# Will this change to a Trainium2 kernel pass its check?

The kernel runs 3 model parts in a row (gemma1b, dsv2, olmo1) on the 8 cores of one Trainium2 chip. It is written with Tile and Bass and kept as a source tree under src/, which a build step joins into one file. The check builds it, runs it in the instruction-level simulator with the race detector on, and compares the outputs with a reference. The source before the change passes.

## The change

~~~diff
--- a/src/schedule.py
+++ b/src/schedule.py
@@ -108,24 +108,25 @@
         d_latent.run(env, d)
         r.gather(3, d.lat[:])
         nc.scalar.preload_act_table_set(GELU)
-        g_ffn.lift_piece(env, g, 4, 7)
-        nc.scalar.preload_act_table_set(LOG_EXP)
+        g_ffn.lift_piece(env, g, 4, 5)
         d_keys.pack(env, d)
         d_queries.run(env, d)
         stream.gate()
         stream.batch(*lifts)
         d_keys.run(env, d)
+    nc.scalar.preload_act_table_set(LOG_EXP)
     d_scores.run(env, d)
     d_mix.run(env, d)
 def dsv2_out(env, d, g, o):
     with Round(env.tc, [d.sums[:], d.hall20[:], d.hall21[:], g.sumsb[:]]) as r:
         r.scatter(0, d.part[:])
+        env.nc.scalar.preload_act_table_set(GELU)
+        g_ffn.lift_piece(env, g, 5, 7)
+        env.nc.scalar.preload_act_table_set(LOG_EXP)
         g_ffn.lower_piece(env, g, 0, 9)
         r.scatter(3, g.partb[:])
         d_attn_out.run(env, d)
-        env.stream.gate()
         d_ffn.prepare_lower(env, d)
-        env.stream.batch(d_layer.lower_loads(env, d)[0])
         r.gather(1, d.h0[:])
         r.gather(2, d.h1[:])
         g_fold.run(env, g, second=True)
@@ -133,7 +134,7 @@
     d_ffn.pack(env, d)
     d_ffn.lift(env, d)
     env.stream.gate()
-    env.stream.batch(*d_layer.lower_loads(env, d)[1:])
+    env.stream.batch(*d_layer.lower_loads(env, d))
     env.stream.batch(*o_layer.loads(env, o)["k"])
     d_ffn.pack_more(env, d)
     d_ffn.lift_piece(env, d, 0, 1)
~~~

## Review

The diff moves the part (5, 7) of g_ffn.lift_piece from the function right ahead of dsv2_out in src/schedule.py into dsv2_out, and delays a stream batch of lower_loads past a gate. What stands around the hunks in src/schedule.py, and which tiles, gates and rounds surround the moved calls?

~~~text
$ cat -n src/schedule.py | sed -n '75,154p'
75	        g_scores.run(env, g)
76	        g_mix.run(env, g)
77	        r.scatter(2, g.yhead[:])
78	        g_attn_out.run(env, g)
79	        stream.gate()
80	        stream.batch(lifts[2])
81	        r.gather(3, g.h20[:])
82	        r.gather(4, g.h21[:])
83	        setup.fill_rest(nc, env.lanes, env.arena, env.c, t)
84	def gemma_ffn(env, g, d):
85	    stream = env.stream
86	    stream.gate(ahead=True)
87	    stream.run(g_layer.lower_loads(env, g))
88	    more = d_layer.attention_loads(env, d)
89	    stream.batch(more["w_kv"])
90	    stream.batch(more["w_q"])
91	    d_ffn.prepare(env, d)
92	    g_ffn.first(env, g)
93	def dsv2_attention(env, d, g, o):
94	    nc, tc, stream = env.nc, env.tc, env.stream
95	    lifts = d_layer.lift_loads(env, d)
96	    with Round(tc, [g.sumsa[:], d.hall0[:], d.hall1[:], d.latall[:]]) as r:
97	        r.scatter(0, g.parta[:])
98	        d_layer.pack(env, d)
99	        g_ffn.lift_piece(env, g, 0, 4)
100	        nc.scalar.preload_act_table_set(LOG_EXP)
101	        g_fold.run(env, g, second=False)
102	        stream.gate()
103	        more = d_layer.attention_loads(env, d)
104	        stream.batch(more["w_lift"], *more["w_o"])
105	        d_entry.run(env, d)
106	        r.gather(1, d.h0[:])
107	        r.gather(2, d.h1[:])
108	        d_latent.run(env, d)
109	        r.gather(3, d.lat[:])
110	        nc.scalar.preload_act_table_set(GELU)
111	        g_ffn.lift_piece(env, g, 4, 7)
112	        nc.scalar.preload_act_table_set(LOG_EXP)
113	        d_keys.pack(env, d)
114	        d_queries.run(env, d)
115	        stream.gate()
116	        stream.batch(*lifts)
117	        d_keys.run(env, d)
118	    d_scores.run(env, d)
119	    d_mix.run(env, d)
120	def dsv2_out(env, d, g, o):
121	    with Round(env.tc, [d.sums[:], d.hall20[:], d.hall21[:], g.sumsb[:]]) as r:
122	        r.scatter(0, d.part[:])
123	        g_ffn.lower_piece(env, g, 0, 9)
124	        r.scatter(3, g.partb[:])
125	        d_attn_out.run(env, d)
126	        env.stream.gate()
127	        d_ffn.prepare_lower(env, d)
128	        env.stream.batch(d_layer.lower_loads(env, d)[0])
129	        r.gather(1, d.h0[:])
130	        r.gather(2, d.h1[:])
131	        g_fold.run(env, g, second=True)
132	def dsv2_ffn(env, d, o):
133	    d_ffn.pack(env, d)
134	    d_ffn.lift(env, d)
135	    env.stream.gate()
136	    env.stream.batch(*d_layer.lower_loads(env, d)[1:])
137	    env.stream.batch(*o_layer.loads(env, o)["k"])
138	    d_ffn.pack_more(env, d)
139	    d_ffn.lift_piece(env, d, 0, 1)
140	    d_ffn.lower(env, d)
141	def tail(env, g, d, o, outs):
142	    nc, tc, stream = env.nc, env.tc, env.stream
143	    y0, y1, y2 = g_output.buffer(env), d_output.buffers(env), o_output.buffer(env)
144	    into = [d.sumsa[:], o.hall[:], o.mixall[:], d.sumsb0[:], d.sumsb1[:], o.res[:], y0[:], y1[0][:], y1[1][:], y2[:]]
145	    with Round(tc, into) as r:
146	        r.scatter(0, d.parta[:])
147	        d_ffn.lift_piece(env, d, 1, 3)
148	        nc.scalar.preload_act_table_set(LOG_EXP)
149	        g_output.rows(env, g)
150	        d_fold.first(env, d)
151	        stream.gate()
152	        more = o_layer.loads(env, o)
153	        stream.batch(*more["qkv"])
154	        stream.batch(*more["v"])
~~~

src/schedule.py shows lift piece 5 to 7 moved from line 111, before the gate at 115 and batch(*lifts) at 116, to after line 122; the gate at 126 disappears. Which definitions do lift_piece, lower_piece, lower_loads, gate and prepare_lower of the diff have in src/?

~~~text
$ grep -rnE 'def (lift_piece|lower_piece|lower_loads|lift_loads|gate|batch|run|prepare_lower|prepare|lower|pack_more)\(|class Stream|lift_piece|prepare_lower' src
src/olmo1/mix.py:4:def run(env, m):
src/olmo1/cache.py:3:def run(env, m, chunk, banks=(0, 1, 2)):
src/olmo1/token.py:3:def run(env, m):
src/olmo1/entry.py:4:def run(env, m, x):
src/gemma1b/mix.py:4:def run(env, m):
src/gemma1b/queries.py:4:def run(env, m):
src/gemma1b/layer.py:7:def lift_loads(env, m):
src/gemma1b/layer.py:9:def lower_loads(env, m):
src/gemma1b/fold.py:4:def run(env, m, second):
src/gemma1b/ffn.py:27:def lift_piece(env, m, first, last):
src/gemma1b/ffn.py:31:def lower_piece(env, m, first, last):
src/gemma1b/scores.py:5:def run(env, m):
src/gemma1b/attn_out.py:4:def run(env, m):
src/gemma1b/entry.py:28:def run(env, m):
src/gemma1b/keys.py:4:def run(env, m):
src/schedule.py:36:def run(tc, ins, outs, stack):
src/schedule.py:99:        g_ffn.lift_piece(env, g, 0, 4)
src/schedule.py:111:        g_ffn.lift_piece(env, g, 4, 7)
src/schedule.py:127:        d_ffn.prepare_lower(env, d)
src/schedule.py:139:    d_ffn.lift_piece(env, d, 0, 1)
src/schedule.py:147:        d_ffn.lift_piece(env, d, 1, 3)
src/schedule.py:164:            d_ffn.lift_piece(env, d, tile, tile + 1)
src/common/stream.py:1:class Stream:
src/common/stream.py:10:    def gate(self, ahead=False):
src/common/stream.py:12:    def batch(self, *loads):
src/common/stream.py:22:    def run(self, batches):
src/common/ffn.py:34:def lower(nc, s, banks, outs, depth, down, hidden, ready, out, columns, view):
src/dsv2/latent.py:4:def run(env, m):
src/dsv2/mix.py:4:def run(env, m):
src/dsv2/queries.py:3:def run(env, m):
src/dsv2/layer.py:15:def lift_loads(env, m):
src/dsv2/layer.py:18:def lower_loads(env, m):
src/dsv2/ffn.py:5:def prepare(env, m):
src/dsv2/ffn.py:8:def prepare_lower(env, m):
src/dsv2/ffn.py:33:def lower(env, m):
src/dsv2/ffn.py:42:def pack_more(env, m):
src/dsv2/ffn.py:48:def lift_piece(env, m, first, last):
src/dsv2/ffn.py:52:def lower_piece(env, m, first, last):
src/dsv2/scores.py:3:def run(env, m):
src/dsv2/attn_out.py:4:def run(env, m):
(42 lines in all)
~~~

The definitions lie in src/gemma1b/ffn.py:27 and 31, src/dsv2/layer.py:15 and 18, src/dsv2/ffn.py:8 and 48, src/common/stream.py:10 and 12. Which tiles and banks does g_ffn.lift_piece at src/gemma1b/ffn.py:27 read and write?

~~~text
$ cat -n src/gemma1b/ffn.py | sed -n '1,60p'
1	from src.common import ffn
2	from src.common.consts import ACT
3	from src.gemma1b.config import FIRST, HIDDEN_TILES, OWN, SPLIT, TILES
4	TILES_ROWS = [(i, rows) for i, (_, rows) in enumerate(HIDDEN_TILES)]
5	AT = [at for at, _ in HIDDEN_TILES]
6	ROWS = [rows for _, rows in HIDDEN_TILES]
7	def _lift(nc, s, m, banks, tiles, hid, a, z, split=0, tick=None):
8	    return ffn.lift(
9	        nc, s, banks, tiles, TILES,
10	        lambda i, k: m.gate[:, k, AT[i] : AT[i] + ROWS[i]],
11	        lambda i, k: m.up[:, k, AT[i] : AT[i] + ROWS[i]],
12	        lambda k: m.hall0[:, :, k, a:z] if k < SPLIT else m.hall1[:, :, k - SPLIT, a:z],
13	        ACT.Gelu_apprx_tanh, lambda i: m.act[:, i, :], lambda i: hid[: ROWS[i], i, :], 8 * (z - a), split, tick,
14	    )
15	def _lower(nc, s, m, banks, outs, hid, part, ready, columns):
16	    ffn.lower(
17	        nc, s, banks, outs, len(ROWS),
18	        lambda n, k: m.down[: ROWS[k], k, 128 * n : 128 * n + 128],
19	        lambda k: hid[: ROWS[k], k, :], ready,
20	        lambda n: part[:, :, n, :], columns, lambda bank: bank.rearrange("p (c t) -> p c t", c=8),
21	    )
22	def first(env, m):
23	    nc, b = env.nc, env.banks
24	    with env.lanes.section("gemma.ffn", [m.hall0, m.hall1, m.gate, m.up, m.down, m.act, m.hida, m.parta, *b[:7]]) as s:
25	        ready = _lift(nc, s, m, b[0:6], TILES_ROWS, m.hida, 0, FIRST, SPLIT, env.stream.tick)
26	        _lower(nc, s, m, b[3:7], range(TILES), m.hida, m.parta, ready, 8 * FIRST)
27	def lift_piece(env, m, first, last):
28	    nc, lanes, b = env.nc, env.lanes, env.banks
29	    with lanes.section("gemma.lift", [m.hall0, m.hall1, m.gate, m.up, m.act, m.hidb, *b[: min(3, last - first)]]) as s:
30	        _lift(nc, s, m, b[0:3], TILES_ROWS[first:last], m.hidb, FIRST, OWN)
31	def lower_piece(env, m, first, last):
32	    nc, lanes, b = env.nc, env.lanes, env.banks
33	    with lanes.section("gemma.lower", [m.hidb, m.down, m.partb, *b[3 : 3 + min(3, last - first)]]) as s:
34	        _lower(nc, s, m, b[3:6], range(first, last), m.hidb, m.partb, (), 8 * (OWN - FIRST))
~~~

The list of definitions put Stream at src/common/stream.py:1 with gate at line 10 and batch at line 12. What does a gate record, and on which engine does a batch wait for it?

~~~text
$ cat -n src/common/stream.py | sed -n '1,50p'
1	class Stream:
2	    DEPTH = 8
3	    def __init__(self, tc):
4	        self.tc, self.turn = tc, 0
5	        self.sems = [tc.alloc_semaphore(f"stream{i}") for i in range(self.DEPTH)]
6	        self.pace, self.ticks, self.need = tc.alloc_semaphore("pace"), 0, 0
7	    def tick(self):
8	        self.tc.nc.tensor.nop().then_inc(self.pace, 1)
9	        self.ticks += 1
10	    def gate(self, ahead=False):
11	        self.need = self.ticks + ahead
12	    def batch(self, *loads):
13	        sem = self.sems[self.turn % self.DEPTH]
14	        tensors = list({id(load[0]): load[0] for load in loads}.values())
15	        with self.tc.tile_critical(name=f"load{self.turn}", done={(sem, 16 * len(loads)): [t[:] for t in tensors]}):
16	            if self.need:
17	                self.tc.nc.sync.wait_ge(self.pace, self.need)
18	                self.need = 0
19	            for tensor, source, *dst in loads:
20	                self.tc.nc.sync.dma_start(dst[0] if dst else tensor[:], source).then_inc(sem, 16)
21	        self.turn += 1
22	    def run(self, batches):
23	        for loads in batches:
24	            self.batch(*loads)
25	def pieces(tensor, source, cuts, dst=None):
26	    dst = tensor[:] if dst is None else dst
27	    edges = [0, *cuts, source.shape[1]]
28	    return [(tensor, source[:, a:z, :], dst[:, a:z, :]) for a, z in zip(edges, edges[1:])]
~~~

Lines 27-30 of src/gemma1b/ffn.py show that a lift piece covers hall0, hall1, gate, up, act, hidb and banks from b[0]; src/common/stream.py shows a gate is a pace count that Sync waits on before loads. Which tiles do the dsv2 loads fill, from src/dsv2/layer.py:15 and 18?

~~~text
$ cat -n src/dsv2/layer.py | sed -n '1,50p'
1	from src.common.stream import pieces
2	def rows(env, name):
3	    return env.ins["dsv2_" + name].rearrange("(k p) n -> p k n", p=128)
4	def attention_loads(env, m):
5	    loads = {name: (w, rows(env, name)) for w, name in ((m.wkv, "w_kv"), (m.wq, "w_q"), (m.lift, "w_lift"))}
6	    loads["w_o"] = pieces(m.wo, rows(env, "w_o"), (1,))
7	    return loads
8	def pack(env, m):
9	    nc = env.nc
10	    with env.lanes.section("dsv2.pack", [m.wq, m.wkv, m.wqr, m.wkr]) as s:
11	        kv = m.wkv[:, :, 512:576].unsqueeze(2).to_broadcast([128, 16, 2, 64])
12	        s.pool.up(nc.gpsimd.tensor_copy(m.wkr[:].rearrange("p k (r e) -> p k r e", r=2), kv))
13	        q = m.wq[:].rearrange("p k (h e) -> p k h e", h=2)[:, :, :, 128:192]
14	        s.pool.up(nc.gpsimd.tensor_copy(m.wqr[:].rearrange("p k (h e) -> p k h e", h=2), q))
15	def lift_loads(env, m):
16	    body = lambda t: t[:, : 16 * 684].rearrange("p (k n) -> p k n", k=16)
17	    return [*pieces(m.gate, rows(env, "w_gate"), (4, 8, 12), body(m.gate)), (m.up, rows(env, "w_up"), body(m.up))]
18	def lower_loads(env, m):
19	    down = env.ins["dsv2_w_down"]
20	    body = down[:640, :].rearrange("(k p) n -> p k n", p=128)
21	    return [*pieces(m.down, body, (2,), m.down[:, :5, :]), (m.down, down[640:, :], m.down[:44, 5, :])]
~~~

Lines 15-21 of src/dsv2/layer.py show lifts filling d.gate and d.up, and the lower loads filling d.down in three transfers. The layout is still unseen. At which offsets does src/gemma1b/plan.py place gate, hall0, act, hidb and down?

~~~text
$ grep -rnE 'gate|hidb|hall0|hall1|\bup\b ?=|\bact\b|down|\bpartb?\b|wkr|wqr|sumsb' src/gemma1b/plan.py
7:    "gate": (W + 22080, [128, 9, 864], BF16),
9:    "down": (W + 53184, [128, 7, 1152], BF16),
42:    "hall0": (A + 32800, [128, 8, 5, 48], BF16),
43:    "hall1": (A + 36640, [128, 8, 4, 48], BF16),
44:    "act": (A, [128, 3, 256], F32),
46:    "hidb": (A + 52096, [128, 7, 128], BF16),
48:    "partb": (A, [128, 8, 9, 16], BF16),
50:    "sumsb": (A + 49792, [128, 8, 9, 16], BF16),
~~~

src/gemma1b/plan.py gives gate at W+22080, hall0 at A+32800 to A+36640 (8*5*48*2 = 3840 bytes), hall1 from A+36640 for 8*4*48*2 = 3072 bytes to A+39712, act at A. What does the sibling src/dsv2/plan.py, the home of the tiles d.part and d.h0 of the hunks, place on these ranges?

~~~text
$ cat -n src/dsv2/plan.py | sed -n '1,75p'
1	from src.common.arena import BF16, F32, WEIGHT as W, WORK as A
2	TABLE = {
3	    "wkv": (W + 69312, [128, 16, 576], BF16),
4	    "wq": (W + 87744, [128, 16, 384], BF16),
5	    "wqr": (W + 100032, [128, 16, 128], BF16),
6	    "lift": (W + 104128, [128, 4, 512], BF16),
7	    "wo": (W + 108224, [128, 2, 2048], BF16),
8	    "gate": (W + 116416, [128, 11040], BF16),
9	    "up": (W, [128, 11040], BF16),
10	    "down": (W + 22080, [128, 6, 2048], BF16),
11	    "wkr": (A + 25152, [128, 16, 128], BF16),
12	    "hall0": (W + 138496, [128, 8, 8, 32], BF16),
13	    "hall1": (W + 142592, [128, 8, 8, 32], BF16),
14	    "xg": (A + 13280, [128, 16, 32], F32),
15	    "sq": (A + 15328, [128, 16, 32], BF16),
16	    "lv": (A + 13280, [128, 4, 256], BF16),
17	    "h0": (A + 16352, [128, 8, 32], BF16),
18	    "h1": (A + 16864, [128, 8, 32], BF16),
19	    "rs": (A + 17376, [128, 32], F32),
20	    "lat": (A + 17504, [128, 5, 32], BF16),
21	    "latg": (A + 17824, [128, 4, 32], F32),
22	    "lsq": (A + 18336, [128, 4, 32], BF16),
23	    "lrs": (A + 18592, [128, 32], F32),
24	    "mix": (A + 18720, [128, 2, 256], BF16),
25	    "latall": (A + 29920, [128, 8, 5, 32], BF16),
26	    "q": (A + 32480, [128, 3, 256], BF16),
27	    "kn": (A + 34016, [128, 2, 256], BF16),
28	    "kr": (A + 35040, [128, 2, 256], BF16),
29	    "v": (A + 36064, [128, 2, 256], BF16),
30	    "t": (A + 47008, [128, 2, 256], F32),
31	    "sm": (W + 146688, [128, 4, 256], F32),
32	    "st": (A + 53888, [128, 16], F32),
33	    "p": (W + 138496, [128, 4, 256], BF16),
34	    "inv": (W + 140544, [128, 2, 256], F32),
35	    "pt": (W + 144640, [128, 2, 2, 256], BF16),
36	    "part": (A + 37088, [128, 8, 16, 32], BF16),
37	    "sums": (A + 22848, [128, 8, 16, 32], BF16),
38	    "x1": (A + 32480, [128, 16, 32], F32),
39	    "hall20": (A + 3328, [128, 8, 8, 32], BF16),
40	    "hall21": (A + 7424, [128, 8, 8, 32], BF16),
41	    "ha0": (A + 17504, [128, 8, 48], BF16),
42	    "ha1": (A + 18272, [128, 8, 48], BF16),
43	    "hb": (A + 37088, [128, 16, 208], BF16),
44	    "act": (A + 34560, [128, 3, 208], F32),
45	    "hida": (A + 19744, [128, 6, 48], BF16),
46	    "hidb": (A, [128, 6, 208], BF16),
47	    "parta": (A + 23232, [128, 8, 16, 6], BF16),
48	    "sumsa": (A + 24768, [128, 8, 16, 6], BF16),
49	    "partb0": (A + 37920, [128, 8, 8, 26], BF16),
50	    "partb1": (A + 41248, [128, 8, 8, 26], BF16),
51	    "sumsb0": (A + 44576, [128, 8, 8, 26], BF16),
52	    "sumsb1": (A + 47904, [128, 8, 8, 26], BF16),
53	    "y1t": (A + 51232, [128, 16, 32], BF16),
54	    "nat0": (A + 23232, [128, 1024], BF16),
55	    "nat1": (A + 20736, [128, 1024], BF16),
56	}
~~~

Overlap: d.q starts at A+32480 and takes 3*256*2 = 1536 bytes to A+34016, past the start A+32800 of g.hall0; d.kn, d.kr, d.v and d.part at 27-29 and 36 cover the rest of hall0 and hall1. Three hazards are named: hall0/hall1 against these tiles, g.gate/g.up against d.down at W+22080, and banks b[0:2] against the scatter round. How does src/common/arena.py, imported at line 1, free and place a tile?

~~~text
$ cat -n src/common/arena.py | sed -n '1,60p'
1	from types import SimpleNamespace
2	from concourse import mybir
3	BF16, F32 = mybir.dt.bfloat16, mybir.dt.float32
4	CONST, WORK, WEIGHT, END = 0, 7936, 62016, 212800
5	class Arena:
6	    def __init__(self, nc, stack):
7	        self.nc = nc
8	        self.base = -(-nc.sbuf_base // 64) * 64
9	        self.slab = stack.enter_context(nc.sbuf_tensor("arena", [128, END // 4], F32, align_bytes=64))
10	        assert nc.sbuf_base - self.base >= END, (nc.sbuf_base, self.base)
11	        self.banks = [stack.enter_context(nc.psum_tensor(f"bank{i}", [128, 512], F32)) for i in range(8)]
12	    def lay(self, prefix, table):
13	        out = {}
14	        for name, (at, shape, dtype) in table.items():
15	            size = 2 if dtype == BF16 else 4
16	            for n in shape[1:]:
17	                size *= n
18	            assert at % 32 == 0 and at + size <= END, (prefix, name, at, size)
19	            out[name] = self.nc.alloc_sbuf_tensor_at(f"{prefix}_{name}", shape, dtype, offset=self.base + at)
20	        return SimpleNamespace(**out)
21	def half(bank):
22	    return bank[:, :].bitcast(BF16)
~~~

src/common/arena.py line 19 lays every tile at a fixed address, so nothing there holds d.q back while g.hall0 is still to be read. d_queries.run at line 114 of src/schedule.py now stands ahead of the moved pieces. Which lines of src/dsv2/queries.py, listed at its line 3, write d.q, which engine does so and under which section?

~~~text
$ cat -n src/dsv2/queries.py | sed -n '1,45p'
1	from src.common.consts import ACT, ALU
2	from src.dsv2.config import SCALE, SPLIT, TILES
3	def run(env, m):
4	    nc, lanes, c, b = env.nc, env.lanes, env.c, env.banks
5	    with lanes.section("dsv2.queries", [m.hall0, m.hall1, m.wq, m.wqr, m.q, m.t, c.turn32, c.cos2, c.sin2, *b[:4]]) as s:
6	        pe, act, dve = s.pe, s.act, s.dve
7	        wide, order = (lambda ap: ap.rearrange("p (c j) -> p c j", c=8)), (lambda ap: ap.rearrange("p (j c) -> p c j", c=8))
8	        full = {}
9	        for i, hall in enumerate((m.hall0, m.hall1)):
10	            for n in (2, 0, 1):
11	                for j in range(SPLIT):
12	                    k = SPLIT * i + j
13	                    w = m.wqr[:, k, :] if n == 2 else m.wq[:, k, 192 * n : 192 * n + 128]
14	                    last = nc.tensor.matmul(b[n][:, :256], w, hall[:, :, j, :], start=k == 0, stop=k == TILES - 1)
15	                if i:
16	                    full[n] = pe.up(last)
17	                elif n == 2:
18	                    env.stream.tick()
19	        for n in (2, 0, 1):
20	            nc.scalar.wait_ge(pe.sem, full[n])
21	            got = act.up(nc.scalar.activation(m.q[:, n, :], b[n][:, :256], ACT.Copy, scale=SCALE))
22	            if n == 2:
23	                nc.tensor.wait_ge(act.sem, got)
24	                swapped = pe.up(nc.tensor.matmul(b[3][:, :256], c.turn32[:, :], m.q[:, 2, :], start=True, stop=True))
25	                nc.vector.wait_ge(act.sem, got)
26	                dve.up(nc.vector.tensor_tensor(wide(m.t[:, 0, :]), wide(m.q[:, 2, :]), order(c.cos2[:]), ALU.mult))
27	                nc.vector.wait_ge(pe.sem, swapped)
28	                t = dve.up(nc.vector.tensor_tensor(wide(m.t[:, 1, :]), wide(b[3][:, :256]), order(c.sin2[:]), ALU.mult))
29	                nc.vector.wait_ge(dve.sem, t)
30	                dve.up(nc.vector.tensor_tensor(m.q[:, 2, :], m.t[:, 0, :], m.t[:, 1, :], ALU.add))
~~~

Line 21 of src/dsv2/queries.py has Scalar write d.q and line 30 has Vector write d.q[:, 2], both over g.hall0, in section dsv2.queries that lists m.q. What decides is whether a section orders by tile name or by address, and whether a later read of an overwritten tile is reported. Where does lib/concourse speak of stale or aliased memory?

~~~text
$ grep -rnE 'stale|[Uu]ninit|owner|was overwritten|clobber|another tensor|released tile|alias' lib/concourse
(library or docs, not printed)
~~~

The grep in lib/concourse pointed to the alias pair and alias hazard counters at lib/concourse/tile_rust.pyi:1074-1076, among 430 lines, and did not show whether a late read is reported. How do the docs pages treat overlapping fixed addresses: are accesses ordered by address, and is a read of another tensor's bytes an error of the simulator?

~~~text
$ grep -rnE 'alloc_sbuf_tensor_at|same bytes|overlapping (tensors|addresses|bytes|ranges|memory)|overwritten|other tensor|another tensor|different tensor|uninitiali|unwritten' docs
(library or docs, not printed)
~~~

The docs grep did not show a report for a late read; it pointed to 02-tile.md lines 154, 160 and 323, of which line 154 treats two tensors that alloc_sbuf_tensor_at placed on shared bytes under different names as aliases. What exact rule do the lines from 148 on give for a read of an alias after another tensor's write?

~~~text
$ cat -n docs/trainium-docs/programming-models/02-tile.md | sed -n '146,182p'
(library or docs, not printed)
~~~

Line 154 of 02-tile.md, in its part on sections with done=, says that Tile takes two tensors laid by alloc_sbuf_tensor_at on shared bytes under different names as aliases and, in code that no section holds and where a section begins or ends, orders accesses to them as it does overlapping accesses to one tensor, so the hall0 overlap is ordered but not protected. The lines from 146 to 182 did not say whether the simulator reports the late read. Which result does the check of the changed kernel give?

## Verdict

1. The change moves g_ffn.lift_piece for pieces 5 and 6 from src/schedule.py:111 to behind line 122, so behind d_queries.run (114). It also drops the gate at 126 and joins the lower loads at 136.
2. src/gemma1b/ffn.py:29 lists g.hall0 and g.hall1 in each piece, and line 12 reads them. src/gemma1b/plan.py places hall0 at A+32800 to A+36640 and hall1 from there to A+39712.
3. src/dsv2/plan.py:26-29 places q, kn, kr and v from A+32480 to A+37088, and line 36 places part at A+37088. src/dsv2/queries.py:21 has Scalar write d.q on A+32480 to A+34016, over the head of hall0. Before, every piece preceded these writes. Now two pieces follow them.
4. Arena.lay (src/common/arena.py:19) uses fixed addresses. By line 154 of the Tile page, accesses to tensors that alloc_sbuf_tensor_at laid on shared bytes under different names are ordered where a section begins or ends, so a race is unlikely, but the order is the wrong one: the lift multiplies bytes of d.q. This weighs most and likely fires.
5. d.down at W+22080 shares bytes with g.gate. Its loads now follow the moved pieces in the source, and the alias rule orders them.
6. Open: the banks b[0:2] and the gate count at 135. Their sections were not all read. Both weigh less. The name likely is a bad read, as hall0's bytes are then another tensor's.

Forecast: bad read.

## The check

~~~text
tile_stack_gemma1b_dsv2_olmo1.py: 49 modules, 1626 lines
E   concourse.bass_interp.WorkerFailure: Worker process crashed during simulation: 1 (exit code 1), 2 (exit code 1), 3 (exit code 1), 4 (exit code 1), 5 (exit code 1), 6 (exit code 1), 7 (exit code 1), 8 (exit code 1)
E   Worker 1 raised RuntimeError: Attempt to read data for sbuf tensor timed_kernel/gemma_hall0_151 (id: 64) accessed memory that's potentially conflicting with
E     - timed_kernel/dsv2_q_186 (debug: Some(OpDebugInfo(OpDebugInfoData { op_name: None, tensorizer_id: None, filename: Some("tile_stack_gemma1b_dsv2_olmo1.py"), lineno: Some(22), bass_funcname: Some("common_arena__Arena.lay"), kernel_name: Some("test_tile_stack_gemma1b_dsv2_olmo1:timed_kernel"), 
E     - timed_kernel/dsv2_kn_187 (debug: Some(OpDebugInfo(OpDebugInfoData { op_name: None, tensorizer_id: None, filename: Some("tile_stack_gemma1b_dsv2_olmo1.py"), lineno: Some(22), bass_funcname: Some("common_arena__Arena.lay"), kernel_name: Some("test_tile_stack_gemma1b_dsv2_olmo1:timed_kernel"), 
E     - timed_kernel/dsv2_kr_188 (debug: Some(OpDebugInfo(OpDebugInfoData { op_name: None, tensorizer_id: None, filename: Some("tile_stack_gemma1b_dsv2_olmo1.py"), lineno: Some(22), bass_funcname: Some("common_arena__Arena.lay"), kernel_name: Some("test_tile_stack_gemma1b_dsv2_olmo1:timed_kernel"), 
E     - timed_kernel/dsv2_v_189 (debug: Some(OpDebugInfo(OpDebugInfoData { op_name: None, tensorizer_id: None, filename: Some("tile_stack_gemma1b_dsv2_olmo1.py"), lineno: Some(22), bass_funcname: Some("common_arena__Arena.lay"), kernel_name: Some("test_tile_stack_gemma1b_dsv2_olmo1:timed_kernel"), 
E    [len(self.mem_ids) = 174]
E   caused by RuntimeError: in instruction I-1635: OpDebugInfo(OpDebugInfoData { op_name: None, tensorizer_id: None, filename: Some("tile_stack_gemma1b_dsv2_olmo1.py"), lineno: Some(200), bass_funcname: Some("common_ffn__lift.<locals>.products"), kernel_name: Some("test_tile_stack_gemma1b_dsv2_olmo1:timed_kernel"), 
E   (The other workers' errors are in this exception's `raised`, and on stderr.)
1 failed
~~~

## Finding the cause

The check names gemma_hall0 read in common_ffn lift after dsv2_q, dsv2_kn, dsv2_kr and dsv2_v lay on its bytes, which settles the first hazard as the cause. Another home for one of the two sides would keep them apart. Which tiles does src/gemma1b/plan.py, which holds hall0 at line 42, place elsewhere on the arena?

~~~text
$ cat -n src/gemma1b/plan.py | sed -n '1,60p'
1	from src.common.arena import BF16, F32, WEIGHT as W, WORK as A
2	TABLE = {
3	    "wk": (W, [128, 9, 256], BF16),
4	    "wv": (W + 4608, [128, 9, 256], BF16),
5	    "wq": (W + 9216, [128, 9, 256], BF16),
6	    "wo": (W + 13824, [128, 2, 1152], BF16),
7	    "gate": (W + 22080, [128, 9, 864], BF16),
8	    "up": (W + 37632, [128, 9, 864], BF16),
9	    "down": (W + 53184, [128, 7, 1152], BF16),
10	    "xo": (A, [128, 1152], BF16),
11	    "xt": (A + 2304, [128, 9, 48], F32),
12	    "sq": (A + 4032, [128, 9, 48], BF16),
13	    "xg": (A + 4896, [128, 9, 48], F32),
14	    "rs": (A + 49600, [128, 48], F32),
15	    "kprod": (A + 6624, [128, 4, 48], F32),
16	    "ksq": (A + 7392, [128, 2, 48], BF16),
17	    "krs": (A + 7584, [128, 48], F32),
18	    "kvo": (A + 7776, [128, 4, 48], BF16),
19	    "kvall": (A + 8160, [128, 8, 4, 48], BF16),
20	    "hmine": (A + 11232, [128, 8, 9, 24], BF16),
21	    "hq": (A + 39712, [128, 8, 9, 24], BF16),
22	    "vt": (A + 47008, [128, 2, 384], BF16),
23	    "v": (A + 43168, [128, 3, 256], BF16),
24	    "qprod": (A + 15168, [128, 4, 192], F32),
25	    "qsq": (A + 18240, [128, 2, 192], BF16),
26	    "qrs": (A + 19008, [128, 192], F32),
27	    "qt": (A + 19776, [128, 2, 192], BF16),
28	    "sm": (A + 20544, [128, 2, 384], F32),
29	    "p": (A + 23616, [128, 2, 384], BF16),
30	    "inv": (A + 25152, [128, 192], F32),
31	    "qraw": (A + 25920, [128, 2, 192], F32),
32	    "kraw": (A + 27456, [128, 2, 48], F32),
33	    "pt": (A + 28224, [128, 3, 192], BF16),
34	    "st": (A + 29376, [128, 16], F32),
35	    "mix": (A + 29440, [128, 2, 192], BF16),
36	    "yhead": (A + 15168, [128, 8, 9, 24], BF16),
37	    "ysums": (A + 49792, [128, 8, 9, 24], BF16),
38	    "t": (A + 30208, [128, 9, 48], F32),
39	    "h20": (A + 31936, [128, 5, 48], BF16),
40	    "h21": (A + 32416, [128, 4, 48], BF16),
41	    "x1": (A + 45280, [128, 9, 48], F32),
42	    "hall0": (A + 32800, [128, 8, 5, 48], BF16),
43	    "hall1": (A + 36640, [128, 8, 4, 48], BF16),
44	    "act": (A, [128, 3, 256], F32),
45	    "hida": (A + 3072, [128, 7, 256], BF16),
46	    "hidb": (A + 52096, [128, 7, 128], BF16),
47	    "parta": (A + 6912, [128, 8, 9, 32], BF16),
48	    "partb": (A, [128, 8, 9, 16], BF16),
49	    "sumsa": (A + 20544, [128, 8, 9, 32], BF16),
50	    "sumsb": (A + 49792, [128, 8, 9, 16], BF16),
51	    "fold": (A + 11520, [128, 9, 32], F32),
52	    "fsq": (A + 12672, [128, 9, 32], BF16),
53	    "nat": (A + 26304, [128, 1152], BF16),
54	}
~~~

src/gemma1b/plan.py lists no free 6912 bytes beside hall0 and hall1 in WORK, so moving d.q, d.kn, d.kr, d.v and d.part looks easier; d.wkv at W+69312 (16*576*2 = 18432 bytes, to W+87744) is a candidate. Which sections of src/dsv2 still use wkv, q, kn, kr, v, part or x1, and where is each last used?

~~~text
$ grep -rnE 'm\.(wkv|q|kn|kr|v|part|x1)\b' src/dsv2
src/dsv2/latent.py:6:    uses = [m.h0, m.h1, m.wkv, m.wkr, m.lat, m.latg, m.lsq, m.lrs, c.ones, c.gain, c.eps, b[5], b[6]]
src/dsv2/latent.py:11:                w = m.wkv[:, k, 128 * n : 128 * n + 128] if n < L else m.wkr[:, k, :]
src/dsv2/mix.py:6:    with env.lanes.section("dsv2.mix", [m.v, m.pt, m.inv, m.mix, m.wo, m.part, c.ones, *b[:7]]) as s:
src/dsv2/mix.py:13:                last = nc.tensor.matmul(b[h][:, :256], m.v[:, k, 128 * h : 128 * h + 128], m.pt[:, h, k, :], start=k == 0, stop=k == 1)
src/dsv2/mix.py:25:            lambda n: m.part[:, :, n, :], 256, lambda bank: bank.rearrange("p (c t) -> p c t", c=8),
src/dsv2/queries.py:5:    with lanes.section("dsv2.queries", [m.hall0, m.hall1, m.wq, m.wqr, m.q, m.t, c.turn32, c.cos2, c.sin2, *b[:4]]) as s:
src/dsv2/queries.py:21:            got = act.up(nc.scalar.activation(m.q[:, n, :], b[n][:, :256], ACT.Copy, scale=SCALE))
src/dsv2/queries.py:24:                swapped = pe.up(nc.tensor.matmul(b[3][:, :256], c.turn32[:, :], m.q[:, 2, :], start=True, stop=True))
src/dsv2/queries.py:26:                dve.up(nc.vector.tensor_tensor(wide(m.t[:, 0, :]), wide(m.q[:, 2, :]), order(c.cos2[:]), ALU.mult))
src/dsv2/queries.py:30:                dve.up(nc.vector.tensor_tensor(m.q[:, 2, :], m.t[:, 0, :], m.t[:, 1, :], ALU.add))
src/dsv2/layer.py:5:    loads = {name: (w, rows(env, name)) for w, name in ((m.wkv, "w_kv"), (m.wq, "w_q"), (m.lift, "w_lift"))}
src/dsv2/layer.py:10:    with env.lanes.section("dsv2.pack", [m.wq, m.wkv, m.wqr, m.wkr]) as s:
src/dsv2/layer.py:11:        kv = m.wkv[:, :, 512:576].unsqueeze(2).to_broadcast([128, 16, 2, 64])
src/dsv2/fold.py:7:    with env.lanes.section(name, [sums, m.x1, m.y1t, c.ident, bank]) as s:
src/dsv2/fold.py:11:        s.dve.up(nc.vector.tensor_tensor(m.y1t[:, tiles, a:z], y, m.x1[:, tiles, a:z], ALU.add))
src/dsv2/scores.py:5:    with lanes.section("dsv2.scores", [m.q, m.kn, m.kr, m.sm, m.p, m.pt, m.st, c.mask2, c.ident, *b[:6]]) as s:
src/dsv2/scores.py:10:            nc.tensor.matmul(b[i][:, :256], m.q[:, h, q], m.kn[:, h, :], start=True, stop=False)
src/dsv2/scores.py:11:            full = pe.up(nc.tensor.matmul(b[i][:, :256], m.q[:, 2, q], m.kr[:, h, :], start=False, stop=True))
src/dsv2/attn_out.py:6:    uses = [m.sums, m.x1, m.sq, m.xg, m.rs, m.h0, m.h1, c.y0t, c.ident, c.ones, c.gain, c.eps, b[6], b[7]]
src/dsv2/attn_out.py:13:        dve.up(nc.vector.tensor_tensor(m.x1[:, :G, :], x, y[:, :G, :], ALU.add))
src/dsv2/attn_out.py:14:        x1 = dve.up(nc.vector.tensor_tensor(m.x1[:, G:, :], x[:, : TILES - G, :], y[:, G:, :], ALU.add))
src/dsv2/attn_out.py:16:        sq = act.up(norms.squares(nc, m.sq[:], m.x1[:]))
src/dsv2/attn_out.py:18:        xg = dve.up(nc.vector.tensor_tensor(m.xg[:], m.x1[:], norms.over_tokens(gain(c, "dsv2_g_m"), OWN), ALU.mult))
src/dsv2/keys.py:8:    with lanes.section("dsv2.keys", [m.latall, m.lv, m.lift, m.kn, m.kr, m.v, m.t, c.turn32, c.cos2, c.sin2, *b[3:8]]) as s:
src/dsv2/keys.py:10:        clear = pool.up(nc.gpsimd.memset(m.kr[:], 0.0))
src/dsv2/keys.py:18:            act.up(nc.scalar.copy(m.kn[:, h, :], b[4 + h][:, :256]))
src/dsv2/keys.py:25:            act.up(nc.scalar.copy(m.v[:, i, :], b[6 + i][:, :256]))
src/dsv2/keys.py:34:            dve.up(nc.vector.tensor_tensor(m.kr[rows, h, :], m.t[rows, 0, :], m.t[rows, 1, :], ALU.add))
~~~

The grep shows src/dsv2/latent.py:6-11 as the last reader of d.wkv beside the pack at src/dsv2/layer.py:10-12, and x1 written in src/dsv2/attn_out.py:13, behind the moved pieces. Which tiles does src/olmo1/plan.py, a sibling of the plans read, put on W+69312 to W+87744?

~~~text
$ cat -n src/olmo1/plan.py | sed -n '1,60p'
1	from src.common.arena import BF16, F32, WEIGHT as W, WORK as A
2	TABLE = {
3	    **{f"k{i}": (W + 71232 + 6144 * i, [128, 24, 128], BF16) for i in range(4)},
4	    "v": (W + 46656, [128, 96, 128], BF16),
5	    "wq": (W + 95808, [128, 16, 256], BF16),
6	    "wk": (W + 104000, [128, 16, 256], BF16),
7	    "wv": (W + 138496, [128, 16, 256], BF16),
8	    "wo0": (W + 112192, [128, 8, 256], BF16),
9	    "wo1": (W + 146688, [128, 8, 256], BF16),
10	    "mean": (A + 11520, [128, 6], F32),
11	    "cen": (A + 11552, [128, 16, 6], F32),
12	    "cg": (A + 11936, [128, 16, 6], F32),
13	    "sq": (A + 12320, [128, 16, 6], BF16),
14	    "rs": (A + 12512, [128, 8], F32),
15	    "h": (A + 12544, [128, 16, 6], BF16),
16	    "hall": (A + 13280, [128, 8, 16, 6], BF16),
17	    "qk": (A + 14816, [128, 192], BF16),
18	    "turned": (A + 15200, [128, 192], F32),
19	    "qr": (A + 15968, [128, 192], BF16),
20	    "vt": (A + 16352, [128, 96], F32),
21	    "prod": (A + 16736, [128, 96], F32),
22	    "s": (A + 17120, [128, 96], F32),
23	    "st": (A + 17504, [128, 16], F32),
24	    "p": (A + 17568, [128, 128], BF16),
25	    "inv": (A + 17824, [128, 96], F32),
26	    "pt": (A + 18336, [128, 96], BF16),
27	    "new": (A + 18528, [128, 128], F32),
28	    "t": (A + 19040, [128, 96], F32),
29	    "mix": (A + 19424, [128, 2, 48], BF16),
30	    "mixall": (A + 52256, [128, 8, 2, 48], BF16),
31	    "res": (A + 30400, [128, 8, 2, 6], BF16),
32	    "resp": (A + 30592, [128, 2, 48], BF16),
33	    "x": (A + 30784, [128, 256], BF16),
34	    "y": (A + 31296, [128, 256], BF16),
35	}
~~~

src/olmo1/plan.py lays the end of v, up to W+71232, and k0 to k2 from there over the range of d.wkv; a write there before d.part has left would clash. Which places in src/ load them through o_layer.loads, and where do the Round, its scatter and the fill of the arena lie?

~~~text
$ grep -rnE 'o_layer\.|def loads|class Round|def scatter|def gather|fill_rest|getattr\(|\.k[0-3]\b|arena\.slab|\.part\[' src
src/olmo1/layer.py:2:def loads(env, m):
src/olmo1/layer.py:7:        "k": [(t, k[:, CHUNK * i : CHUNK * i + CHUNK, :]) for i, t in enumerate((m.k0, m.k1, m.k2, m.k3))],
src/olmo1/cache.py:5:    keys = (m.k0, m.k1, m.k2, m.k3)[chunk]
src/olmo1/scores.py:7:    keys = (m.k0, m.k1, m.k2, m.k3)
src/schedule.py:83:        setup.fill_rest(nc, env.lanes, env.arena, env.c, t)
src/schedule.py:122:        r.scatter(0, d.part[:])
src/schedule.py:138:    env.stream.batch(*o_layer.loads(env, o)["k"])
src/schedule.py:153:        more = o_layer.loads(env, o)
src/common/setup.py:94:def fill_rest(nc, lanes, arena, c, t):
src/common/exchange.py:4:class Round:
src/common/exchange.py:16:    def gather(self, i, mine, pattern="R p n t -> S p R n t"):
src/common/exchange.py:18:    def scatter(self, i, mine, pattern="R p S n t -> S p R n t"):
src/dsv2/mix.py:25:            lambda n: m.part[:, :, n, :], 256, lambda bank: bank.rearrange("p (c t) -> p c t", c=8),
src/build.py:52:            if ours and (n not in self.tree.body or getattr(n, "level", 0)):
src/build.py:85:        at = f"{path_of(self.name)}:{getattr(n, 'lineno', 0)}"
src/build.py:116:            outer = [*a.defaults, *filter(None, a.kw_defaults), *getattr(n, "decorator_list", ())]
src/build.py:117:            outer += [x for x in (*(y.annotation for y in args), getattr(n, "returns", None)) if x]
~~~

src/schedule.py:138 is where the o_layer "k" loads start, after the Round with d.part closes; fill_rest is at src/common/setup.py:94. What does Round in src/common/exchange.py:4 do at entry and exit with the source tile of a scatter, so that a later load on its bytes waits?

~~~text
$ cat -n src/common/exchange.py | sed -n '1,50p'
1	from concourse import mybir
2	from concourse.libnrt import get_dma_mask_from_physical, logical_to_physical_core_id, PhysicalAddress
3	CHIP = [list(range(8))]
4	class Round:
5	    def __init__(self, tc, into):
6	        self.tc, self.into = tc, into
7	    def __enter__(self):
8	        self.ctx = self.tc.collective(replica_groups=CHIP, shared_outs=self.into, sems=len(self.into))
9	        self.cc = self.ctx.__enter__()
10	        return self
11	    def __exit__(self, *exc):
12	        return self.ctx.__exit__(*exc)
13	    def _send(self, i, mine, **how):
14	        count = self.cc.remote_dma_broadcast_einops(self.into[i], mine, remote_sem=self.cc.sems[i], **how)
15	        self.cc.wait_inc(self.cc.sems[i], count, acquire=[self.into[i]])
16	    def gather(self, i, mine, pattern="R p n t -> S p R n t"):
17	        self._send(i, mine, repeat=pattern)
18	    def scatter(self, i, mine, pattern="R p S n t -> S p R n t"):
19	        self._send(i, mine, rearrange=pattern)
20	    def to_rank0(self, i, mine, place):
21	        tc, cc, every = self.tc, self.cc, self.into[i]
22	        tc.nc.sync.dma_start(place(0), mine)
23	        for arm in tc.SwitchCoreId(engines=[mybir.EngineType.Pool], n=128):
24	            rank = arm.logical % 8
25	            if rank:
26	                pid, rid, mask = _route(arm, 0)
27	                cc.remote_dma(place(rank), mine, remote_sem=cc.sems[i], pid=pid, routing_id=rid, dma_engine_mask=mask)
28	            else:
29	                phys = [logical_to_physical_core_id(arm.logical + r, arm.node_id_4) for r in range(8)]
30	                total = sum(get_dma_mask_from_physical(p, phys[0]).bit_count() for p in phys[1:])
31	                cc.wait_inc(cc.sems[i], total, acquire=[every])
32	def _route(arm, rank):
33	    phys = logical_to_physical_core_id(arm.logical - arm.logical % 8 + rank, arm.node_id_4)
34	    to = PhysicalAddress.from_phys(phys, node_id=arm.node_id_4)
35	    return to.pnc, to.rid, get_dma_mask_from_physical(int(arm) % 128, phys)
36	def on_rank0(tc, body):
37	    for arm in tc.SwitchCoreId(engines=[mybir.EngineType.SP], n=128):
38	        if arm.logical % 8 == 0:
39	            body()
~~~

src/common/exchange.py:14-15 sends d.part by remote_dma_broadcast_einops, and shared_outs names only the four target tiles, none at W+69312. Remaining is the split into pieces 4 to 5 and 5 to 7. Does lift in src/common/ffn.py, the helper named by the crash, index act and banks relative to the piece?

~~~text
$ cat -n src/common/ffn.py | sed -n '1,60p'
1	from src.common.consts import ALU
2	def lift(nc, s, banks, tiles, depth, gate, up, moving, act_fn, act, hidden, columns, split=0, tick=None):
3	    pe, sc, dve = s.pe, s.act, s.dve
4	    ring, counts, fulls = 3 if split else len(banks), [], {}
5	    def products(bank, at, w, m, ks):
6	        for k in ks:
7	            last = nc.tensor.matmul(bank[: w(m, k).shape[-1], at : at + columns], w(m, k), moving(k), start=k == 0, stop=k == depth - 1)
8	        return last
9	    if split:
10	        for ks in (range(split), range(split, depth)):
11	            for i, (m, _) in enumerate(tiles[:ring]):
12	                products(banks[2 * i], 0, gate, m, ks)
13	                last = products(banks[2 * i + 1], 0, up, m, ks)
14	                if ks[-1] == depth - 1:
15	                    fulls[i] = pe.up(last)
16	                elif i == 0 and tick:
17	                    tick()
18	    for i, (m, rows) in enumerate(tiles):
19	        wide = split and i < ring
20	        bank, second = (banks[2 * i], banks[2 * i + 1]) if wide else (banks[i % ring],) * 2
21	        at = 0 if wide else 256
22	        if not wide:
23	            if i >= ring:
24	                nc.tensor.wait_ge(dve.sem, counts[i - ring])
25	            products(bank, 0, gate, m, range(depth))
26	            fulls[i] = pe.up(products(bank, 256, up, m, range(depth)))
27	        nc.scalar.wait_ge(pe.sem, fulls[i])
28	        if i >= ring:
29	            nc.scalar.wait_ge(dve.sem, counts[i - ring])
30	        lit = sc.up(nc.scalar.activation(act(i % ring)[:rows, :columns], bank[:rows, :columns], act_fn))
31	        nc.vector.wait_ge(sc.sem, lit)
32	        counts.append(dve.up(nc.vector.tensor_tensor(hidden(m), act(i % ring)[:rows, :columns], second[:rows, at : at + columns], ALU.mult)))
33	    return counts
34	def lower(nc, s, banks, outs, depth, down, hidden, ready, out, columns, view):
35	    pe, sc, dve = s.pe, s.act, s.dve
36	    ring, freed = len(banks), []
37	    for i, n in enumerate(outs):
38	        bank = banks[i % ring]
39	        if i >= ring:
40	            line, count = freed[i - ring]
41	            nc.tensor.wait_ge(line.sem, count)
42	        for k in range(depth):
43	            if i == 0 and ready:
44	                nc.tensor.wait_ge(dve.sem, ready[min(max(k, 2), len(ready) - 1)])
45	            last = nc.tensor.matmul(bank[:, :columns], down(n, k), hidden(k), start=k == 0, stop=k == depth - 1)
46	        full = pe.up(last)
47	        if i % 2:
48	            nc.vector.wait_ge(pe.sem, full)
49	            freed.append((dve, dve.up(nc.vector.tensor_copy(out(n), view(bank[:, :columns])))))
50	        else:
51	            nc.scalar.wait_ge(pe.sem, full)
52	            freed.append((sc, sc.up(nc.scalar.copy(out(n), view(bank[:, :columns])))))
53	def fold(nc, pe, ident, bank, parts, columns, tick=None):
54	    for r in range(8):
55	        last = nc.tensor.matmul(bank[:, :columns], ident[:, :], parts(r), start=r == 0, stop=r == 7)
56	        if tick and r == 0:
57	            tick()
58	    return pe.up(last)
~~~

src/common/ffn.py:18-32 indexes banks and act by the position i in the piece, so pieces 4 to 5 and 5 to 7 are split soundly. The new home W+69312 to W+82112 (1536+1024+1024+1024+8192 = 12800 bytes) lies inside the finished d.wkv and ends before W+87744. Does the check pass with d.q, d.kn, d.kr, d.v and d.part there?

The message names gemma_hall0, read in products of src/common/ffn.py:7 while dsv2_q, dsv2_kn, dsv2_kr and dsv2_v lie on its bytes. g.hall0 is A+32800 to A+36640; src/dsv2/plan.py:26-29 puts these four tiles on A+32480 to A+37088, and line 36 puts d.part on A+37088 to A+45280, over the rest of g.hall1. Queries and keys write the four tiles, mix writes d.part. The change's g_ffn.lift_piece(env, g, 5, 7) in dsv2_out runs behind these writes and multiplies their bytes as moving operand; before, at the old line 111, it ran ahead of them. d.wkv is finished after d_latent.run, and olmo's k0 to k2 load there behind the round.

~~~diff
--- a/src/dsv2/plan.py
+++ b/src/dsv2/plan.py
@@ -23,17 +23,17 @@
     "lrs": (A + 18592, [128, 32], F32),
     "mix": (A + 18720, [128, 2, 256], BF16),
     "latall": (A + 29920, [128, 8, 5, 32], BF16),
-    "q": (A + 32480, [128, 3, 256], BF16),
-    "kn": (A + 34016, [128, 2, 256], BF16),
-    "kr": (A + 35040, [128, 2, 256], BF16),
-    "v": (A + 36064, [128, 2, 256], BF16),
+    "q": (W + 69312, [128, 3, 256], BF16),
+    "kn": (W + 70848, [128, 2, 256], BF16),
+    "kr": (W + 71872, [128, 2, 256], BF16),
+    "v": (W + 72896, [128, 2, 256], BF16),
     "t": (A + 47008, [128, 2, 256], F32),
     "sm": (W + 146688, [128, 4, 256], F32),
     "st": (A + 53888, [128, 16], F32),
     "p": (W + 138496, [128, 4, 256], BF16),
     "inv": (W + 140544, [128, 2, 256], F32),
     "pt": (W + 144640, [128, 2, 2, 256], BF16),
-    "part": (A + 37088, [128, 8, 16, 32], BF16),
+    "part": (W + 73920, [128, 8, 16, 32], BF16),
     "sums": (A + 22848, [128, 8, 16, 32], BF16),
     "x1": (A + 32480, [128, 16, 32], F32),
     "hall20": (A + 3328, [128, 8, 8, 32], BF16),
~~~

The check likely passes: the late lift pieces find g.hall0 and g.hall1 intact, and d.q, d.kn, d.kr, d.v and d.part lie on d.wkv after its last read. The olmo k loads then likely wait for the scatter of d.part. A stall on Sync behind that wait is the remaining risk.

~~~text
tile_stack_gemma1b_dsv2_olmo1.py: 49 modules, 1626 lines
Relative error of output 0 in the simulator: 5.003e-03
Relative error of output 1 in the simulator: 6.582e-03
Relative error of output 2 in the simulator: 7.500e-03
1 passed
~~~

The fix was run again with one part left out at a time (lines of the changed kernel):
- src/dsv2/plan.py:26: needed; without it: E   concourse.bass_interp.WorkerFailure: Worker process crashed during simulation: 1 (exit code 1), 2 (exit code 1), 3 (exit code 1), 4 (exit code 1), 5 (exit code 1), 6 (exit code 1), 7 (exit code 1)
- src/dsv2/plan.py:36: needed; without it: E   concourse.bass_interp.WorkerFailure: Worker process crashed during simulation: 1 (exit code 1), 3 (exit code 1), 4 (exit code 1), 5 (exit code 1), 6 (exit code 1), 7 (exit code 1), 8 (exit code 1)

## Why

The change moved g_ffn lift pieces 5 and 6 into dsv2_out, behind d_queries, d_keys and d_mix. Each piece reads g.hall0 and g.hall1, laid at A+32800 to A+39712. src/dsv2/plan.py had d.q, d.kn, d.kr, d.v and d.part on overlapping bytes, written by those three steps. The failing run names gemma_hall0, read in products of src/common/ffn.py, in conflict with dsv2_q, dsv2_kn, dsv2_kr and dsv2_v. Moving the five tiles to W+69312 onward passed. Leaving out line 26's part or line 36's of that patch crashed again, but those printed lines name no tile, so d.part's clash with g.hall1 rests on the offsets.

In these runs, the lift reads held when no write to another tile on their bytes came between the filling of g.hall0 and g.hall1 and these reads, and failed when such writes did.

Read before the verdict: src/schedule.py:75-154, src/gemma1b/ffn.py:1-60, src/common/stream.py:1-50, src/dsv2/layer.py:1-50, src/dsv2/plan.py:1-75, src/common/arena.py:1-60, src/dsv2/queries.py:1-45, docs/trainium-docs/programming-models/02-tile.md:146-182.
